# Will this change to a Trainium2 kernel pass its check?

The kernel runs 3 model parts in a row (tinyllama, hgrn, minicpm2) on the 8 cores of one Trainium2 chip. It is written with Tile and Bass and kept as a source tree under src/, which a build step joins into one file. The check builds it, runs it in the instruction-level simulator with the race detector on, and compares the outputs with a reference. The source before the change passes.

## The change

~~~diff
--- a/src/common/order.py
+++ b/src/common/order.py
@@ -25,6 +25,9 @@
 def step(*stages):
     for s in stages:
         next(s, None)
+def pause(gaps):
+    for _ in range(gaps):
+        yield
 def weave(main, *others):
     left = list(others)
     for _ in main:
--- a/src/common/pipes.py
+++ b/src/common/pipes.py
@@ -21,11 +21,10 @@
         lo = in_.base_partition()
         inst = pe.transpose(out(bank.h), in_, cx.consts.eye[lo : lo + k, lo : lo + k])
     return bank, cx.pe.tick(inst)
-def turn_out(cx, x, width, out, gains, *after, step=1):
+def turn_out(cx, x, width, out, gains, *after):
     nc, n = cx.nc, x.shape[0]
     widths = [min(128, width - 128 * b) for b in range(-(-width // 128))]
-    cols = [slice(b, width, step) if step > 1 else slice(128 * b, 128 * b + w) for b, w in enumerate(widths)]
-    bank, mark = turn(cx, [(lambda h, b=b, w=w: h[0:w, n * b : n * b + n], x[:, c]) for (b, w), c in zip(enumerate(widths), cols)], *after)
+    bank, mark = turn(cx, [(lambda h, b=b, w=w: h[0:w, n * b : n * b + n], x[:, 128 * b : 128 * b + w]) for b, w in enumerate(widths)], *after)
     cx.hold(nc.scalar, mark)
     for b, w in enumerate(widths):
         inst = nc.scalar.activation(out[0:w, n * b : n * b + n], bank.h[0:w, n * b : n * b + n], ACT.Copy, scale=gains[0:w, b : b + 1])
--- a/src/common/rows.py
+++ b/src/common/rows.py
@@ -1,22 +1,12 @@
 def plain(w, cols=None, p=128):
     src = w.rearrange("(k p) n -> p k n", p=p)
     return [(lambda t: t[:], src if cols is None else src[:, :, cols])]
-def paired(w, at, width, slab, cols=None):
+def paired(w, at, width, slab):
     v = w.rearrange("(c r) n -> r c n", r=slab)
-    if cols is not None:
-        v = v[:, :, cols]
     whole = slab // 128
     out = [(lambda t, b=b: t[:, 8 * b : 8 * b + 8, at : at + width], v[128 * b : 128 * b + 128]) for b in range(whole)]
-    rest = v[128 * whole : slab].rearrange("r (c h) n -> r h c n", h=2)
-    for h in range(2):
-        out.append((lambda t, h=h: t[64 * h : 64 * h + 64, 8 * whole : 8 * whole + 4, at : at + width], rest[:, h]))
-    return out
-def short(pieces, run=256):
-    out = []
-    for part, src in pieces:
-        for lo in range(0, src.shape[-1], run):
-            cut = lambda a, lo=lo: a[(slice(None),) * (len(a.shape) - 1) + (slice(lo, min(lo + run, a.shape[-1])),)]
-            out.append((lambda t, part=part, cut=cut: cut(part(t)), cut(src)))
+    rest = w.rearrange("(i h r) n -> i h r n", h=2, r=slab)[:, :, 128 * whole : slab, :]
+    out += [(lambda t, i=i: t[:, 8 * whole + i, at : at + width], rest[i]) for i in range(4)]
     return out
 def join_halves(cx, every, col, n, *after):
     v = every.rearrange("p (c h) f -> p c h f", h=2)
--- a/src/minicpm2/weights.py
+++ b/src/minicpm2/weights.py
@@ -1,5 +1,5 @@
 from src.common.order import Mark
-from src.common.rows import paired, plain, short
+from src.common.rows import paired, plain
 from src.common.stream import Load
 from src.common.types import ALU
 from src.minicpm2.config import BLOCKS, E, FF, FF_BLOCKS, FF_ROWS, GROUPS, N, OWN, QKV
@@ -13,7 +13,7 @@
         Load("wqkv3", [128, 12, QKV], qkv),
         Load("v3", [128, N, BLOCKS * E], cache("v_past")),
         Load("wo3", [64, 8 * GROUPS, OWN], plain(ins["w_o"], p=64)),
-        Load("wgu3", [128, 12, 2 * FF], short(paired(ins["w_gate"], 0, FF, OWN) + paired(ins["w_up"], FF, FF, OWN), 240)),
+        Load("wgu3", [128, 12, 2 * FF], paired(ins["w_gate"], 0, FF, OWN) + paired(ins["w_up"], FF, FF, OWN)),
         Load("wd3", [FF_ROWS, 32, OWN], [(lambda t: t[:].rearrange("p (c j) n -> p c (j n)", j=FF_BLOCKS), ins["w_down"].rearrange("(c p j) n -> p c (j n)", p=FF_ROWS, j=FF_BLOCKS))]),
     ]
 def vectors(ins):
@@ -22,7 +22,7 @@
     nc, ins = cx.nc, cx.inputs("minicpm2")
     sem = cx.tc.alloc_semaphore("minicpm2_rotary")
     for j, n in enumerate(("cos", "sin")):
-        nc.scalar.dma_start(out=p.cs[:, j, :], in_=ins[n].rearrange("o e -> (o e)").partition_broadcast(N)).then_inc(sem, 16)
+        nc.gpsimd.dma_start(out=p.cs[:, j, :], in_=ins[n].rearrange("o e -> (o e)").partition_broadcast(N)).then_inc(sem, 16)
     p.cs_in = Mark(sem, 32)
 def shape_rotary(cx, p):
     dve = cx.nc.vector
--- a/src/schedule.py
+++ b/src/schedule.py
@@ -2,7 +2,7 @@
 from types import SimpleNamespace
 from src.common.consts import Consts
 from src.common.context import Context
-from src.common.order import run, step, weave
+from src.common.order import pause, run, step, weave
 from src.common.pipes import warm
 from src.common.stream import Gate, Stream
 from src.common.vectors import Vectors, own_rows
@@ -24,8 +24,8 @@
     ti, hi, mi = cx.inputs("tinyllama"), cx.inputs("hgrn"), cx.inputs("minicpm2")
     cx.consts = Consts(cx)
     names, pieces = own_rows(h_weights.vectors(hi) + m_weights.vectors(mi))
-    t.vectors = h.vectors = m.vectors = Vectors(cx, "late", names, pieces, cx.nc.scalar)
-    t.own = Vectors(cx, "own_g", ["even", "odd"], t_weights.own_pieces(ti)(cx), cx.nc.gpsimd, step=2)
+    t.vectors = h.vectors = m.vectors = Vectors(cx, "late", names, pieces, cx.nc.gpsimd)
+    t.own = Vectors(cx, "own_g", ["g", "g+"], t_weights.own_pieces(cx, ti), cx.nc.gpsimd)
     t.gains = Vectors(cx, "gains", range(16), t_weights.gain_pieces(ti), cx.nc.scalar, step=4)
     gate = lambda d, i: Gate(lambda: d.get(i))
     tl, hl, ml = t_weights.loads(cx, ti), h_weights.loads(hi), m_weights.loads(mi)
@@ -49,8 +49,6 @@
     cx.consts.identity()
     t.gains.load()
     cx.consts.masks()
-    t.vectors.load(t.vectors.cleared)
-    m_weights.rotary(cx, m.p)
     cx.exchange.open()
     t.gains.turn()
     for i in three:
@@ -59,7 +57,9 @@
     projects, attends, outputs, x1s, ins, outs, y0s = ([f(cx, t, i) for i in three] for f in (t_project.project, t_attend.attend, t_output.output, t_output.finish, t_in.ffn_in, t_out.ffn_out, t_out.finish))
     t.own.load()
     t_weights.own_columns(cx, t.p)
+    t.vectors.load(t.vectors.cleared)
     h_weights.bias(cx, h.p)
+    m_weights.rotary(cx, m.p)
     warm(cx, 8, t.p.hT[0][:, 0:4, :].rearrange("p k t -> p (k t)"), *t.hT[0])
     step(*projects[:2])
     run(projects[0])
@@ -77,7 +77,7 @@
     run(outputs[2])
     step(x1s[1])
     t_in.join_columns(cx, t)
-    weave(ins[0], x1s[1], x1s[2])
+    weave(ins[0], x1s[1], pause(5), x1s[2])
     run(ins[1])
     h_weights.forget_bias(cx, h)
     m_weights.shape_rotary(cx, m.p)
--- a/src/tinyllama/entry.py
+++ b/src/tinyllama/entry.py
@@ -5,9 +5,6 @@
 def entry(cx, s, i):
     nc, p = cx.nc, s.p
     x, here = cx.stream.get(f"x{i}")
-    ss, mean, r = (p.cols[:, 3 * i + j : 3 * i + j + 1] for j in range(3))
-    m = squares(cx, p.wide_junk[:], x[:], ss, here)
-    s.r[i] = inverse_root(cx, r, mean, ss, D, m)
     s.hT[i] = []
     for half in range(2):
         k0 = 8 * half
@@ -18,5 +15,8 @@
         end = cx.dve.tick(nc.vector.tensor_tensor(p.hT[i][:, k0 : k0 + 8, :], bank.h.rearrange("p (k t) -> p k t", t=128), gain, ALU.mult))
         cx.arena.small.give(bank, end)
         s.hT[i].append(end)
-    cx.stream.free(f"x{i}", m, cx.act.now())
+    ss, mean, r = (p.cols[:, 3 * i + j : 3 * i + j + 1] for j in range(3))
+    squared = squares(cx, p.wide_junk[:], x[:], ss, here)
+    s.r[i] = inverse_root(cx, r, mean, ss, D, squared)
+    cx.stream.free(f"x{i}", m, squared)
 
--- a/src/tinyllama/output.py
+++ b/src/tinyllama/output.py
@@ -19,7 +19,7 @@
     s.x1[i] = cx.dve.tick(nc.vector.tensor_tensor(p.x1[:, i, :], bank.f[:, 0:256], p.xown[:, i, :], ALU.add))
     cx.arena.wide.give(bank, s.x1[i])
     yield
-    end = turn_out(cx, xb, 256, p.x1m[i], s.own.cols[:], b, s.own.ready, step=2)
+    end = turn_out(cx, xb, 256, p.x1m[i], s.own.cols[:], b, s.own.ready)
     s.x1_turned[i] = cx.pe.now()
     stat = squares(cx, p.junk[:], p.x1[:, i, :], p.x1m[i][:].bitcast(F32)[:, 128:129], s.x1[i])
     s.x1all[i] = cx.exchange.gather(f"x1{i}", p.x1all[i][:], p.x1m[i][:], end, stat)
--- a/src/tinyllama/weights.py
+++ b/src/tinyllama/weights.py
@@ -22,21 +22,21 @@
         Load("wd", [128, WHOLE + 1, D], [(lambda t: t[:, 0:WHOLE, :], down), (lambda t: t[0:HALF, WHOLE, :], ins["w_down"][128 * WHOLE : FF, :])]),
     ]
 def _rows_of_x1(w):
-    view = lambda rows, p: w[rows, :].rearrange("(c p j) n -> p c (j n)", p=p, j=2)
-    cut = lambda t: t[:].rearrange("p (c j) n -> p c (j n)", j=2)
-    return [
-        (lambda t: cut(t)[0:96], view(slice(0, NEXT_D), 96)),
-        (lambda t: cut(t)[96:128], view(slice(NEXT_D, D), 32)),
-    ]
+    out = [(lambda t: t[:].rearrange("p (c h) n -> p c h n", h=2)[:, :, 0], w[0:NEXT_D, :].rearrange("(c r) n -> r c n", r=NEXT)[0:128])]
+    for c in range(8):
+        near, far = NEXT * c + 128, NEXT_D + REST * c
+        pair = w[near : near + 2 * (far - near), :].rearrange("(h r) n -> h r n", h=2)[:, 0:REST, :] if near + 2 * (far - near) <= D else None
+        out += [(lambda t, c=c: t[:, 2 * c + 1], pair)] if pair is not None else [(lambda t, c=c, h=h: t[64 * h : 64 * h + 64, 2 * c + 1], w[r : r + REST, :]) for h, r in enumerate((near, far))]
+    return out
 def gain_pieces(ins):
     return [(slice(0, 4), slice(0, 512), ins["g_a"].rearrange("(g n) -> g n", g=4))]
-def own_pieces(ins):
+def own_pieces(cx, ins):
     g = ins["g_m"]
-    at = lambda cx: [
-        (0, slice(0, NEXT), lambda e: g[bass.ds(cx.pid(e) * NEXT, NEXT)]),
-        (0, slice(NEXT, OWN), lambda e: g[bass.ds(cx.pid(e) * REST + NEXT_D, REST)]),
+    return [
+        (0, slice(0, 128), lambda e: g[bass.ds(cx.pid(e) * NEXT, 128)]),
+        (1, slice(0, 64), lambda e: g[bass.ds(cx.pid(e) * NEXT + 128, 64)]),
+        (1, slice(64, 128), lambda e: g[bass.ds(cx.pid(e) * REST + NEXT_D, 64)]),
     ]
-    return at
 def own_columns(cx, p):
     pool, sem = cx.nc.gpsimd, cx.tc.alloc_semaphore("xown_in")
     x, pid = cx.inputs("tinyllama")["x"].rearrange("(i p) n -> p i n", p=T), cx.pid(cx.nc.gpsimd)
~~~

## Review

The diff moves squares() and inverse_root() behind the transposes in entry() of src/tinyllama/entry.py and changes the marks given to stream.free. Which mark does m hold after the loop, and what does each transposing half wait for?

~~~text
$ cat -n src/tinyllama/entry.py | sed -n '1,30p'
1	from src.common.norm import inverse_root, squares
2	from src.common.pipes import turn
3	from src.common.types import ALU
4	from src.tinyllama.config import D, STEP
5	def entry(cx, s, i):
6	    nc, p = cx.nc, s.p
7	    x, here = cx.stream.get(f"x{i}")
8	    ss, mean, r = (p.cols[:, 3 * i + j : 3 * i + j + 1] for j in range(3))
9	    m = squares(cx, p.wide_junk[:], x[:], ss, here)
10	    s.r[i] = inverse_root(cx, r, mean, ss, D, m)
11	    s.hT[i] = []
12	    for half in range(2):
13	        k0 = 8 * half
14	        cols = [512 * (k // STEP) + k % STEP for k in range(k0, k0 + 8)]
15	        bank, m = turn(cx, [(lambda h, k=k: h[:, 128 * k : 128 * k + 128], x[:, c : c + 512 - STEP + 1 : STEP]) for k, c in enumerate(cols)], here)
16	        gain = s.gains.cols[:, k0 : k0 + 8].unsqueeze(2).to_broadcast([128, 8, 128])
17	        cx.hold(nc.vector, m, s.gains.ready)
18	        end = cx.dve.tick(nc.vector.tensor_tensor(p.hT[i][:, k0 : k0 + 8, :], bank.h.rearrange("p (k t) -> p k t", t=128), gain, ALU.mult))
19	        cx.arena.small.give(bank, end)
20	        s.hT[i].append(end)
21	    cx.stream.free(f"x{i}", m, cx.act.now())
~~~

In src/tinyllama/entry.py, m after the loop is the mark from turn at line 15, so the changed free still gets a transposing mark plus squared; each half's turn is passed here. The entry hunk next leads to the definitions: where are squares, inverse_root, turn_out, Vectors and the stream's free defined, and who calls turn_out and Vectors?

~~~text
$ grep -rnE 'def (squares|inverse_root|turn_out|turn|own_rows|free|get|ready|tick|hold|pid|weave|own_columns|rotary|short|paired)\b|class |Vectors\(|\.own\.|turn_out\(|paired\(|cs_in|xown_in|\bsquares\(' src
src/minicpm2/output.py:16:    end = turn_out(cx, p.xb, OWN, p.xm[1], s.vectors.col("m_g_m", 2), b)
src/minicpm2/output.py:17:    stat = squares(cx, p.junk[0:N, 0:OWN], p.x1[:], p.xm[1][0:N].bitcast(F32)[:, N : N + 1], s.x1)
src/minicpm2/weights.py:10:        qkv += paired(ins[n], lo, w, OWN)
src/minicpm2/weights.py:16:        Load("wgu3", [128, 12, 2 * FF], short(paired(ins["w_gate"], 0, FF, OWN) + paired(ins["w_up"], FF, FF, OWN), 240)),
src/minicpm2/weights.py:21:def rotary(cx, p):
src/minicpm2/weights.py:26:    p.cs_in = Mark(sem, 32)
src/minicpm2/weights.py:29:    cx.hold(dve, p.cs_in)
src/minicpm2/entry.py:23:    stat = squares(cx, p.junk[0:N, 0:OWN], p.res[:], p.xm[0][0:N].bitcast(F32)[:, N : N + 1], s.res)
src/schedule.py:27:    t.vectors = h.vectors = m.vectors = Vectors(cx, "late", names, pieces, cx.nc.scalar)
src/schedule.py:28:    t.own = Vectors(cx, "own_g", ["even", "odd"], t_weights.own_pieces(ti)(cx), cx.nc.gpsimd, step=2)
src/schedule.py:29:    t.gains = Vectors(cx, "gains", range(16), t_weights.gain_pieces(ti), cx.nc.scalar, step=4)
src/schedule.py:60:    t.own.load()
src/schedule.py:72:    t.own.turn()
src/common/norm.py:2:def squares(cx, junk, x, out, *after):
src/common/norm.py:6:def inverse_root(cx, out, mean, ss, width, *after):
src/common/arena.py:12:class Bank:
src/common/arena.py:15:class Ring:
src/common/arena.py:22:class Arena:
src/common/stream.py:2:class Load:
src/common/stream.py:11:class Pad:
src/common/stream.py:14:class Gate:
src/common/stream.py:17:class Stream:
src/common/stream.py:65:    def get(self, name):
src/common/stream.py:70:    def free(self, name, *marks):
src/common/order.py:3:class Progress:
src/common/order.py:6:    def tick(self, inst):
src/common/order.py:12:class Holds:
src/common/order.py:28:def weave(main, *others):
src/common/rows.py:4:def paired(w, at, width, slab, cols=None):
src/common/rows.py:14:def short(pieces, run=256):
src/common/consts.py:5:class Consts:
src/common/vectors.py:3:class Vectors:
src/common/vectors.py:19:    def turn(self):
src/common/vectors.py:33:def own_rows(vectors):
src/common/pipes.py:15:def turn(cx, blocks, *after):
src/common/pipes.py:24:def turn_out(cx, x, width, out, gains, *after, step=1):
src/common/exchange.py:3:class Exchange:
src/common/context.py:5:class Context:
src/common/context.py:15:    def pid(self, engine):
src/tinyllama/ffn_out.py:23:    out = turn_out(cx, y, 256, p.y0m[i], s.vectors.col("h_g_a", 2), end, s.vectors.ready)
(57 lines in all)
~~~

The grep showed the late vectors and t.own built in src/schedule.py lines 27-28, and t.own loaded at line 60 and turned at line 72. Following the Vectors calls of the diff: how many increments does load issue, what do turn and cleared wait for, and how do names, step and pieces place rows of the tile?

~~~text
$ cat -n src/common/vectors.py | sed -n '1,60p'
1	from src.common.order import Mark
2	from src.common.types import ACT, F32
3	class Vectors:
4	    def __init__(self, cx, name, names, pieces, engine, step=1):
5	        self.cx, self.name, self.step, self.pieces, self.engine = cx, name, step, pieces, engine
6	        self.index, self.rows = {n: j for j, n in enumerate(names)}, len(names) // step
7	        self.stage = cx.arena.tile("const", name + "_rows", [self.rows, 128 * step])
8	        self.cols = cx.arena.tile("const", name + "_cols", [128, len(names)], F32)
9	    def clear(self):
10	        self.cleared = self.cx.pool.tick(self.cx.nc.gpsimd.memset(self.stage[:], 0.0))
11	    def load(self, *after):
12	        sem = self.cx.tc.alloc_semaphore(self.name + "_in")
13	        self.cx.hold(self.engine, *after)
14	        for rows, cols, src in self.pieces:
15	            src = src(self.engine) if callable(src) else src
16	            dst = self.stage[rows, cols] if isinstance(rows, slice) else self.stage[rows : rows + 1, cols]
17	            self.engine.dma_start(out=dst, in_=src if isinstance(rows, slice) else src.unsqueeze(0)).then_inc(sem, 16)
18	        self.mark = Mark(sem, 16 * len(self.pieces))
19	    def turn(self):
20	        cx, nc, step, n = self.cx, self.cx.nc, self.step, self.rows
21	        bank, free = cx.arena.small.take()
22	        cx.hold(nc.tensor, *free, self.mark, cx.consts.ready)
23	        for j in range(step):
24	            inst = nc.tensor.transpose(bank.h[:, 32 * j : 32 * j + n], self.stage[:, j : 128 * step : step], cx.consts.eye[0:n, 0:n])
25	        m = cx.pe.tick(inst)
26	        cx.hold(nc.scalar, m)
27	        out = self.cols[:].rearrange("p (g j) -> p j g", j=step)
28	        src = bank.h[:, 0 : 32 * step].rearrange("p (j g) -> p j g", j=step)[:, :, 0:n]
29	        self.ready = cx.act.tick(nc.scalar.activation(out, src, ACT.Copy))
30	        cx.arena.small.give(bank, self.ready)
31	    def col(self, name, count=1):
32	        return self.cols[:, self.index[name] : self.index[name] + count]
33	def own_rows(vectors):
34	    names = [n + end for n, _ in vectors for end in ("", "+")]
35	    pieces = [p for j, (_, v) in enumerate(vectors) for p in ((2 * j, slice(0, 128), v[0:128]), (2 * j + 1, slice(0, 64), v[128:192]))]
36	    return names, pieces
~~~

The diff moves the late vector load and rotary and adds pause in src/schedule.py: what surrounds those lines, and which calls stand ahead of t.own.load, own_columns, bias and rotary?

~~~text
$ cat -n src/schedule.py | sed -n '18,95p'
18	        with tc.tile_critical(name="layers", done=done):
19	            body(cx, t, h, m)
20	            finished(cx, done, h, m)
21	        stores(cx, h, m)
22	def states(cx):
23	    t, h, m = SimpleNamespace(), SimpleNamespace(), SimpleNamespace()
24	    ti, hi, mi = cx.inputs("tinyllama"), cx.inputs("hgrn"), cx.inputs("minicpm2")
25	    cx.consts = Consts(cx)
26	    names, pieces = own_rows(h_weights.vectors(hi) + m_weights.vectors(mi))
27	    t.vectors = h.vectors = m.vectors = Vectors(cx, "late", names, pieces, cx.nc.scalar)
28	    t.own = Vectors(cx, "own_g", ["even", "odd"], t_weights.own_pieces(ti)(cx), cx.nc.gpsimd, step=2)
29	    t.gains = Vectors(cx, "gains", range(16), t_weights.gain_pieces(ti), cx.nc.scalar, step=4)
30	    gate = lambda d, i: Gate(lambda: d.get(i))
31	    tl, hl, ml = t_weights.loads(cx, ti), h_weights.loads(hi), m_weights.loads(mi)
32	    t.x1all, t.y0T, h.mixed, h.x1all, h.parts, m.seen = {}, {}, {}, {}, {}, {}
33	    rotary = lambda: t_weights.rotary(cx, t.p)
34	    cx.stream = Stream(cx, [*tl[:6], rotary, *tl[6:-1], gate(t.x1all, 1), tl[-1], *hl[:-1], gate(h.mixed, 1), hl[-1], gate(h.x1all, 2), *ml[:3], gate(m.seen, "x"), *ml[3:]])
35	    t.p = t_plan.plan(cx)
36	    h.p = h_plan.plan(cx, t.p)
37	    m.p = m_plan.plan(cx, h.p)
38	    for s, names in ((t, "r hT projected turned v qkT p_read pT_read attended mixT mixed x1 x1_turned hid parts down y0 y0all"), (h, "s x1 x1_turned hid y1 y1all")):
39	        for n in names.split():
40	            setattr(s, n, {})
41	    t.glu_done, t.next = None, h.p
42	    h.y0all, h.y0T, h.y0, h.trailed, h.done, h.gate_free = t.y0all, t.y0T, t.y0, [None, None], [None, None], [None, None]
43	    m.keys = {}
44	    return t, h, m
45	def body(cx, t, h, m):
46	    three = range(3)
47	    t.vectors.clear()
48	    cx.stream.advance()
49	    cx.consts.identity()
50	    t.gains.load()
51	    cx.consts.masks()
52	    t.vectors.load(t.vectors.cleared)
53	    m_weights.rotary(cx, m.p)
54	    cx.exchange.open()
55	    t.gains.turn()
56	    for i in three:
57	        t_entry.entry(cx, t, i)
58	    t_weights.shape_rotary(cx, t.p)
59	    projects, attends, outputs, x1s, ins, outs, y0s = ([f(cx, t, i) for i in three] for f in (t_project.project, t_attend.attend, t_output.output, t_output.finish, t_in.ffn_in, t_out.ffn_out, t_out.finish))
60	    t.own.load()
61	    t_weights.own_columns(cx, t.p)
62	    h_weights.bias(cx, h.p)
63	    warm(cx, 8, t.p.hT[0][:, 0:4, :].rearrange("p k t -> p (k t)"), *t.hT[0])
64	    step(*projects[:2])
65	    run(projects[0])
66	    step(projects[2])
67	    run(projects[1])
68	    weave(attends[0], projects[2])
69	    step(attends[1], attends[1])
70	    run(outputs[0], attends[1])
71	    t.vectors.turn()
72	    t.own.turn()
73	    step(attends[2], attends[2])
74	    run(outputs[1])
75	    step(x1s[0])
76	    weave(attends[2], x1s[0])
77	    run(outputs[2])
78	    step(x1s[1])
79	    t_in.join_columns(cx, t)
80	    weave(ins[0], x1s[1], x1s[2])
81	    run(ins[1])
82	    h_weights.forget_bias(cx, h)
83	    m_weights.shape_rotary(cx, m.p)
84	    run(ins[2])
85	    run(outs[0], outs[1])
86	    step(y0s[0])
87	    weave(outs[2], y0s[0])
88	    step(y0s[1])
89	    h.glu_done = t.glu_done
90	    h.trail_free = [t.down[2]]
91	    h_gates.join_columns(cx, h)
92	    gates, h_x1s, h_ins = ([f(cx, h, i) for i in three] for f in (h_gates.gates, h_output.finish, h_in.ffn_in))
93	    part = cx.exchange.ends("part")
94	    weave(gates[0], y0s[1])
95	    step(y0s[2])
~~~

The diff changes the piece lists of the load wgu3 and of _rows_of_x1, and the marks of stream.free: how does Stream place tiles, count increments per piece, and what do get, free and a gate wait for?

~~~text
$ cat -n src/common/stream.py | sed -n '1,80p'
1	from src.common.order import Mark
2	class Load:
3	    def __init__(self, name, shape, pieces):
4	        self.name, self.shape, self.pieces = name, shape, pieces
5	        self.after, self.freed, self.mark, self.tile = [], None, None, None
6	    def bytes(self):
7	        n = 2
8	        for x in self.shape[1:]:
9	            n *= x
10	        return -(-n // 32) * 32
11	class Pad:
12	    def __init__(self, size):
13	        self.size = size
14	class Gate:
15	    def __init__(self, mark):
16	        self.mark = mark
17	class Stream:
18	    SEMS = 14
19	    def __init__(self, cx, loads):
20	        self.cx, self.queue = cx, [x for x in loads if not isinstance(x, Pad)]
21	        self.loads = {x.name: x for x in loads if isinstance(x, Load)}
22	        self.sems = [cx.tc.alloc_semaphore(f"stream{k}") for k in range(self.SEMS)]
23	        self.counts, self.sent = [0] * self.SEMS, 0
24	        size = cx.arena.end["ring"] - cx.arena.start["ring"]
25	        head, live = 0, []
26	        for x in loads:
27	            if isinstance(x, Pad):
28	                head += x.size
29	            if not isinstance(x, Load):
30	                continue
31	            if head + x.bytes() > size:
32	                head = 0
33	            lo, hi = head, head + x.bytes()
34	            x.after = [y for a, b, y in live if a < hi and lo < b]
35	            left = [(a, min(b, lo), y) for a, b, y in live if a < lo] + [(max(a, hi), b, y) for a, b, y in live if b > hi]
36	            live = left + [(lo, hi, x)]
37	            x.tile = cx.arena.tile("ring", x.name, x.shape, at=lo)
38	            head = hi
39	    def advance(self):
40	        cx, nc = self.cx, self.cx.nc
41	        while self.queue and self._may_go(self.queue[0]):
42	            x = self.queue.pop(0)
43	            if isinstance(x, Gate):
44	                cx.hold(nc.sync, x.mark())
45	                continue
46	            if callable(x):
47	                x()
48	                continue
49	            if not x.pieces:
50	                x.mark = [m for y in x.after for m in y.freed]
51	                continue
52	            k = self.sent % self.SEMS
53	            self.sent += 1
54	            if self.counts[k]:
55	                cx.hold(nc.sync, Mark(self.sems[k], self.counts[k]))
56	            for y in x.after:
57	                cx.hold(nc.sync, *y.freed)
58	            for part, source in x.pieces:
59	                source = source(nc.sync) if callable(source) else source
60	                nc.sync.dma_start(out=part(x.tile), in_=source).then_inc(self.sems[k], 16)
61	                self.counts[k] += 16
62	            x.mark = Mark(self.sems[k], self.counts[k])
63	    def _may_go(self, x):
64	        return x.mark() is not None if isinstance(x, Gate) else callable(x) or all(y.freed is not None for y in x.after)
65	    def get(self, name):
66	        self.advance()
67	        x = self.loads[name]
68	        assert x.mark is not None, f"{name} has not been sent for"
69	        return x.tile, x.mark
70	    def free(self, name, *marks):
71	        self.loads[name].freed = marks
72	        self.advance()
~~~

Vectors.load for the late vectors holds its engine on the cleared mark before its DMAs (src/common/vectors.py line 13), and Stream.free hands the marks to the later loads placed over its ring bytes, on the sync queue. The diff drops step= and cols=, and not all earlier hits were printed: which callers and readers of turn_out, paired, own_pieces, x1m, x1all and the moved names exist?

~~~text
$ grep -rnE 'step=|paired\(|short\(|_rows_of_x1|turn_out|own_pieces|x1m\b|x1all|\.own\b|xown|p\.cs\b|"cs"|cs_in|wide_junk' src
src/minicpm2/output.py:2:from src.common.pipes import chain, turn_out
src/minicpm2/output.py:16:    end = turn_out(cx, p.xb, OWN, p.xm[1], s.vectors.col("m_g_m", 2), b)
src/minicpm2/output.py:18:    s.x1all = cx.exchange.gather("x13", p.xall[1][:], p.xm[1][:], end, stat)
src/minicpm2/values.py:8:    new = cx.dve.tick(nc.vector.tensor_scalar(p.new[:], cx.consts.own[:], p.p[:, PAST : PAST + 1], None, ALU.mult))
src/minicpm2/plan.py:7:    p.cs = tile("const", "cs3", [N, 2, 32])
src/minicpm2/weights.py:10:        qkv += paired(ins[n], lo, w, OWN)
src/minicpm2/weights.py:16:        Load("wgu3", [128, 12, 2 * FF], short(paired(ins["w_gate"], 0, FF, OWN) + paired(ins["w_up"], FF, FF, OWN), 240)),
src/minicpm2/weights.py:25:        nc.scalar.dma_start(out=p.cs[:, j, :], in_=ins[n].rearrange("o e -> (o e)").partition_broadcast(N)).then_inc(sem, 16)
src/minicpm2/weights.py:26:    p.cs_in = Mark(sem, 32)
src/minicpm2/weights.py:29:    cx.hold(dve, p.cs_in)
src/minicpm2/weights.py:31:        cx.dve.tick(dve.tensor_copy(p.cos[:, 32 * h : 32 * h + 32], p.cs[:, 0, :]))
src/minicpm2/weights.py:32:        p.ready = cx.dve.tick(dve.tensor_scalar(p.sin[:, 32 * h : 32 * h + 32], p.cs[:, 1, :], (-1.0, 1.0)[h], None, ALU.mult))
src/minicpm2/ffn.py:12:    joined = join_halves(cx, x[:], N, N, s.x1all)
src/minicpm2/ffn.py:13:    r = gathered_root(cx, p.cols[0:N, 0:3], x[:], 8, D, N, s.x1all)
src/minicpm2/ffn.py:17:        m = cx.pe.tick(chain(cx, bank.f[0:N, 0:FF], [(t, w[:, k, FF * h : FF * h + FF]) for k, t in enumerate(operand(x))], {0: [*free, here, s.x1all], 8: [joined]}))
src/schedule.py:28:    t.own = Vectors(cx, "own_g", ["even", "odd"], t_weights.own_pieces(ti)(cx), cx.nc.gpsimd, step=2)
src/schedule.py:29:    t.gains = Vectors(cx, "gains", range(16), t_weights.gain_pieces(ti), cx.nc.scalar, step=4)
src/schedule.py:32:    t.x1all, t.y0T, h.mixed, h.x1all, h.parts, m.seen = {}, {}, {}, {}, {}, {}
src/schedule.py:34:    cx.stream = Stream(cx, [*tl[:6], rotary, *tl[6:-1], gate(t.x1all, 1), tl[-1], *hl[:-1], gate(h.mixed, 1), hl[-1], gate(h.x1all, 2), *ml[:3], gate(m.seen, "x"), *ml[3:]])
src/schedule.py:60:    t.own.load()
src/schedule.py:72:    t.own.turn()
src/schedule.py:113:    cx.arena.retire([*t.p.mixed, *t.p.x1all, t.p.wide_junk, *h.p.y0T, *h.p.x1all], cx.progress())
src/common/rows.py:4:def paired(w, at, width, slab, cols=None):
src/common/rows.py:14:def short(pieces, run=256):
src/common/consts.py:11:        self.own = tile("const", "own", [72, 24], F32)
src/common/consts.py:27:        self.own_in = self.load(self.own, np.arange(72)[:, None] // 3 == np.arange(24)[None, :])
src/common/vectors.py:4:    def __init__(self, cx, name, names, pieces, engine, step=1):
src/common/pipes.py:24:def turn_out(cx, x, width, out, gains, *after, step=1):
src/tinyllama/ffn_out.py:2:from src.common.pipes import turn_out
src/tinyllama/ffn_out.py:23:    out = turn_out(cx, y, 256, p.y0m[i], s.vectors.col("h_g_a", 2), end, s.vectors.ready)
src/tinyllama/output.py:2:from src.common.pipes import turn_out
src/tinyllama/output.py:16:    cx.hold(nc.vector, m, p.xown_in, s.x1_turned.get(i - 2))
src/tinyllama/output.py:18:    b = cx.dve.tick(nc.vector.tensor_tensor(xb[:], bank.f[:, 0:256], p.xown[:, i, :], ALU.add))
src/tinyllama/output.py:19:    s.x1[i] = cx.dve.tick(nc.vector.tensor_tensor(p.x1[:, i, :], bank.f[:, 0:256], p.xown[:, i, :], ALU.add))
src/tinyllama/output.py:22:    end = turn_out(cx, xb, 256, p.x1m[i], s.own.cols[:], b, s.own.ready, step=2)
src/tinyllama/output.py:24:    stat = squares(cx, p.junk[:], p.x1[:, i, :], p.x1m[i][:].bitcast(F32)[:, 128:129], s.x1[i])
src/tinyllama/output.py:25:    s.x1all[i] = cx.exchange.gather(f"x1{i}", p.x1all[i][:], p.x1m[i][:], end, stat)
src/tinyllama/plan.py:6:    p.cs = tile("const", "cs", [128, 3, 2, 32])
src/tinyllama/plan.py:23:    p.x1m = [tile("flow", f"x1m{i}", [128, 258]) for i in three]
src/tinyllama/plan.py:26:    p.xown = tile("flow", "xown", [128, 3, 256])
(70 lines in all)
~~~

turn_out takes step=2 at src/tinyllama/output.py line 22, and the diff drops it there; 30 further hits were not printed. The hunk of order.py adds pause beside weave: how do hold, tick, step, run and weave treat same-engine marks and unfinished generators?

~~~text
$ cat -n src/common/order.py | sed -n '1,45p'
1	from collections import namedtuple
2	Mark = namedtuple("Mark", "sem value")
3	class Progress:
4	    def __init__(self, tc, name):
5	        self.sem, self.count = tc.alloc_semaphore(name), 0
6	    def tick(self, inst):
7	        inst.then_inc(self.sem, 1)
8	        self.count += 1
9	        return Mark(self.sem, self.count)
10	    def now(self):
11	        return Mark(self.sem, self.count) if self.count else None
12	class Holds:
13	    def __init__(self):
14	        self.passed = {}
15	    def __call__(self, engine, *marks):
16	        for m in marks:
17	            if m is None or self.passed.get((engine.engine, m.sem.name), 0) >= m.value:
18	                continue
19	            engine.wait_ge(m.sem, m.value)
20	            self.passed[engine.engine, m.sem.name] = m.value
21	def run(*stages):
22	    for s in stages:
23	        for _ in s:
24	            pass
25	def step(*stages):
26	    for s in stages:
27	        next(s, None)
28	def weave(main, *others):
29	    left = list(others)
30	    for _ in main:
31	        while left:
32	            if next(left[0], left) is left:
33	                left.pop(0)
34	                continue
35	            break
36	    run(*left)
~~~

Holds.__call__ waits on a mark of the same engine too (src/common/order.py lines 15-20), and weave runs leftovers to their end (line 36). From entry.py lines 9-10: which engine and instructions do squares and inverse_root use, and which mark do they return?

~~~text
$ grep -rnE '.*' src/common/norm.py
1:from src.common.types import ACT, ALU, AX, EPS, F32
2:def squares(cx, junk, x, out, *after):
3:    cx.hold(cx.nc.scalar, cx.squared, *after)
4:    cx.squared = cx.act.tick(cx.nc.scalar.activation(junk, x, ACT.Square, accum_out=out))
5:    return cx.squared
6:def inverse_root(cx, out, mean, ss, width, *after):
7:    nc, n = cx.nc, out.shape[0]
8:    cx.hold(nc.vector, *after)
9:    m = cx.dve.tick(nc.vector.tensor_scalar(mean, ss, 1.0 / width, EPS, ALU.mult, ALU.add))
10:    cx.hold_pool(m, cx.consts.ready)
11:    return cx.pool.tick(nc.gpsimd.tensor_tensor(out, mean, cx.consts.minus_half[0:n], ALU.pow))
12:def gathered_root(cx, cols, every, slots, width, n, *after):
13:    nc = cx.nc
14:    pitch = every.shape[2] // 2
15:    parts = every[0:n].rearrange("p c f -> p (c f)").bitcast(F32).rearrange("p (c f) -> p f c", f=pitch)[:, pitch - 1, 0:slots]
16:    cx.hold(nc.vector, *after)
17:    m = cx.dve.tick(nc.vector.tensor_reduce(cols[:, 0:1], parts, AX.X, ALU.add))
18:    return inverse_root(cx, cols[:, 2:3], cols[:, 1:2], cols[:, 0:1], width, m)
19:def row(cx, out, scale, *after):
20:    nc = cx.nc
21:    bank, free = cx.arena.small.take()
22:    cx.hold(nc.tensor, *free, cx.consts.ready, *after)
23:    m = cx.pe.tick(nc.tensor.matmul(bank.f[:, 0:128], scale.to_broadcast([128, 128]), cx.consts.eye32[:], start=True, stop=True))
24:    cx.hold(nc.scalar, m)
25:    end = cx.act.tick(nc.scalar.activation(out, bank.f[:, 0:128], ACT.Copy))
26:    cx.arena.small.give(bank, end)
27:    return end
~~~

squares runs one ScalarE activation and returns its own mark (norm.py lines 3-5), so PE mark m and squared cover both reads of x by entry. The weave hunk and output.py line 22 lead here: which banks and marks does finish hold across its yields, and what runs in its last step?

~~~text
$ cat -n src/tinyllama/output.py | sed -n '1,32p'
1	from src.common.norm import squares
2	from src.common.pipes import turn_out
3	from src.common.reduce import add_parts, groups_of, send_partial
4	from src.common.types import ALU, F32
5	from src.tinyllama.config import NEXT, REST, T
6	def output(cx, s, i):
7	    p = s.p
8	    w, here = cx.stream.get("wo")
9	    lhs = [p.mixT[i][:, 128 * k : 128 * k + 128] for k in range(2)]
10	    s.mixed[i] = yield from send_partial(cx, f"mix{i}", p.stage[i % 2], p.mixed[i], groups_of(NEXT, REST), lhs, [w[:, k, :] for k in range(2)], here, s.mixT[i], *cx.exchange.ends(f"mix{i - 2}"))
11	    if i == 2:
12	        cx.stream.free("wo", cx.pe.now())
13	def finish(cx, s, i):
14	    nc, p = cx.nc, s.p
15	    bank, m = add_parts(cx, p.mixed[i], slice(0, T), s.mixed[i])
16	    cx.hold(nc.vector, m, p.xown_in, s.x1_turned.get(i - 2))
17	    xb = p.xb[i % 2]
18	    b = cx.dve.tick(nc.vector.tensor_tensor(xb[:], bank.f[:, 0:256], p.xown[:, i, :], ALU.add))
19	    s.x1[i] = cx.dve.tick(nc.vector.tensor_tensor(p.x1[:, i, :], bank.f[:, 0:256], p.xown[:, i, :], ALU.add))
20	    cx.arena.wide.give(bank, s.x1[i])
21	    yield
22	    end = turn_out(cx, xb, 256, p.x1m[i], s.own.cols[:], b, s.own.ready, step=2)
23	    s.x1_turned[i] = cx.pe.now()
24	    stat = squares(cx, p.junk[:], p.x1[:, i, :], p.x1m[i][:].bitcast(F32)[:, 128:129], s.x1[i])
25	    s.x1all[i] = cx.exchange.gather(f"x1{i}", p.x1all[i][:], p.x1m[i][:], end, stat)
~~~

finish gives its wide bank back before its yield (output.py lines 20-21) and takes none across it; line 25 fills s.x1all[i]. Following weave(ins[0], x1s[1], pause(5), x1s[2]) from schedule.py line 80: which rows of x1all does ffn_in pair with the wgu chunks, and how many yields and banks does it have?

~~~text
$ cat -n src/tinyllama/ffn_in.py | sed -n '1,60p'
1	from src.common.glu import glu_columns
2	from src.common.norm import gathered_root, row
3	from src.common.pipes import chain
4	from src.tinyllama.config import D, FF, HALF, T, WHOLE
5	def join_columns(cx, s):
6	    half, room = cx.stream.get("gu_half")
7	    for j, n in enumerate(("w_gate", "w_up")):
8	        w, here = cx.stream.get(n)
9	        cx.hold_pool(here, *room)
10	        s.half = cx.pool.tick(cx.nc.gpsimd.tensor_copy(half[:, :, HALF * j : HALF * j + HALF], w[:, :, 128 * WHOLE : FF]))
11	def _block(cx, s, b):
12	    if b == 2 * WHOLE:
13	        half, _ = cx.stream.get("gu_half")
14	        return (lambda k: half[:, k, :]), s.half
15	    w, here = cx.stream.get(("w_gate", "w_up")[b % 2])
16	    c = 128 * (b // 2)
17	    return (lambda k: w[:, k, c : c + 128]), here
18	def ffn_in(cx, s, i):
19	    nc, p = cx.nc, s.p
20	    x, arrived = p.x1all[i], s.x1all[i]
21	    cols = p.cols[:, 24 + 3 * (i % 2) : 27 + 3 * (i % 2)]
22	    r = gathered_root(cx, cols, x[:], 8, D, 128, arrived)
23	    x_tiles = [x[:, k // 2, T * (k % 2) : T * (k % 2) + T] for k in range(16)]
24	    g, u, rest = (cx.arena.wide.take() for _ in range(3))
25	    marks = {}
26	    for b in range(2 * WHOLE + 1):
27	        block, here = _block(cx, s, b)
28	        (bank, free), at = ((g, u)[b % 2], b // 2) if b < 8 else (rest, b - 8)
29	        waits = [*free, here, arrived]
30	        marks[b] = cx.pe.tick(chain(cx, bank.f[:, T * at : T * at + T], [(block(k), x_tiles[k]) for k in range(16)], {0: waits}))
31	        if b == 1:
32	            line = row(cx, p.row[i][:], cols[:, 2:3], r)
33	        if b == 7:
34	            blocks = lambda v: v.rearrange("p (b t) -> p b t", t=T)
35	            read, s.glu_done = glu_columns(cx, p.glu, blocks(p.hid[i][:, 0:512]), blocks(g[0].f), blocks(u[0].f), p.row[i][:], 4, 128, marks[7], line, s.glu_done)
36	            cx.arena.wide.give(g[0], read)
37	            cx.arena.wide.give(u[0], read)
38	        if b < 2 * WHOLE:
39	            yield
40	    if i == 2:
41	        for load in ("w_gate", "w_up", "gu_half"):
42	            cx.stream.free(load, marks[2 * WHOLE])
43	    f, hid, one = rest[0].f, p.hid[i], lambda v: v.unsqueeze(1)
44	    glu_columns(cx, p.glu, one(hid[:, 512:640]), one(f[:, 0:128]), one(f[:, 128:256]), p.row[i][:], 1, 128, marks[10], line, s.glu_done)
45	    read, s.glu_done = glu_columns(cx, p.glu, one(hid[0:64, 640:768]), one(f[0:64, 256:384]), one(f[64:128, 256:384]), p.row[i][:], 1, 64, cx.dve.now())
46	    cx.arena.wide.give(rest[0], read)
47	    s.hid[i] = s.glu_done
~~~

x_tiles[k] is column block k%2 of core k//2 (ffn_in.py line 23), which matches chunks 2c and 2c+1 of the changed _rows_of_x1; the first step of x1s[2] falls at the sixth yield, after b=5. paired now sends a [2,64,n] source to a [128,n] part: does dma_start in lib refuse unequal shapes?

~~~text
$ grep -rnE 'def dma_start|shape mismatch|same (shape|number of elements)|out\.shape (!=|==)|(assert|if) .*in_\.shape|def (balance|_?balance_aps?|dma_balance)|num_elem.*(==|!=)|not_same_shape|\.size\(\) (==|!=)' lib/concourse
(library or docs, not printed)
~~~

The grep pointed to balance_aps at lib/concourse/ap_utils_rust.pyi line 35 and to no shape refusal of dma_start among its printed lines, so the [2,64,n] source against a [128,n] part stays open. For that piece of paired: what does lib/concourse/bass.py compare of a DMA's two sides, shape or size of the access patterns?

~~~text
$ grep -rnE 'balance_aps|def .*dma|assert.*(out|in_|dst|src)[a-z_]*\.(shape|size|ndim|num_elem|free_size|dtype)|(size|shape|elements).*(mismatch|must|match|equal)' lib/concourse/bass.py
(library or docs, not printed)
~~~

Those lines of lib/concourse/bass.py hold no shape comparison for a plain dma_start, so whether a [2,64,n] source may fill a [128,n] part stays open; their sizes are equal and a refusal weighs less than acceptance. The marks, layouts and weave order that were read show no other fault. Does the changed kernel pass the check?

## Verdict

1. Entry: squares moves behind the transposes. The loop's m is a PE mark of the last turn, and squared is the mark of the ScalarE read of x (norm.py 3-5). free hands both to later loads (stream.py 56-57), so the overwrite stays ordered.
2. Late vectors: scalar waited on the memset before its DMAs. Now gpsimd does, and Holds waits on its own engine's marks (order.py 15-20). turn still waits for all pieces (vectors.py 18, 22).
3. Own gains: three pieces write both 128-column rows, so nothing unwritten is transposed. Columns g and g+ follow the blocks of turn_out.
4. Weights: chunks 2c and 2c+1 hold rows of core c in the order that ffn_in.py 23 reads. The paired branch never applies there: near + 2(far - near) = 2944 - 64c, with NEXT 192 and REST 64 (likely values, config unread), exceeds 2048.
5. pause(5): x1s[2] starts at the sixth yield, with g, u and rest still held, as at the first yield before. finish gives its bank back before yielding, and weave runs leftovers to their end. The arena was not read.
6. Rotary: the issuing engine changes and the call moves behind the entries and the late load; the DVE still waits for cs_in, and cs3 lies in const.
7. The heaviest risk is paired's [2,64,n] source into [128,n]: the rows agree, but acceptance of unequal shapes stays open, likely fine. The kernel likely passes.

Forecast: passes.

## The check

~~~text
tile_stack_tinyllama_hgrn_minicpm2.py: 44 modules, 1441 lines
Relative error of output 0 in the simulator: 4.346e-03
Relative error of output 1 in the simulator: 6.054e-03
Relative error of output 2 in the simulator: 5.971e-03
1 passed
~~~

## What the pass rests on

The changed kernel passed, so accepting paired's unequal shapes is settled for this run. The entry hunk leaves the ScalarE read of x guarded at free by squared alone, now that act.now() is gone. From the tinyllama loads in the diff: which loads follow x0 to x2 in the ring, with which shapes and in which order?

~~~text
$ cat -n src/tinyllama/weights.py | sed -n '1,60p'
1	from concourse import bass
2	from src.common.order import Mark
3	from src.common.rows import plain
4	from src.common.stream import Load, Pad
5	from src.common.types import ALU
6	from src.tinyllama.config import D, FF, HALF, KEYS, NEXT, NEXT_D, OWN, QUERY, REST, STEP, T, TILES, WHOLE
7	def loads(cx, ins):
8	    x = [Load(f"x{i}", [128, D], [(lambda t: t[:], ins["x"][T * i : T * i + T, :])]) for i in range(TILES)]
9	    view = lambda n: ins[n].rearrange("(g p j) n -> p g (j n)", p=128, j=STEP)
10	    qkv = [Load(n, [128, 16, w], [(lambda t: t[:].rearrange("p (g j) n -> p g (j n)", j=STEP), view(n))]) for n, w in (("w_q", QUERY), ("w_k", KEYS), ("w_v", KEYS))]
11	    gu = [Load(n, [128, 16, FF], _rows_of_x1(ins[n])) for n in ("w_gate", "w_up")]
12	    down = ins["w_down"][0 : 128 * WHOLE, :].rearrange("(k p) n -> p k n", p=128)
13	    return [
14	        x[0],
15	        *qkv,
16	        x[1],
17	        x[2],
18	        Load("wo", [128, 2, D], plain(ins["w_o"])),
19	        Pad(5632),
20	        *gu,
21	        Load("gu_half", [128, 16, 2 * HALF], []),
22	        Load("wd", [128, WHOLE + 1, D], [(lambda t: t[:, 0:WHOLE, :], down), (lambda t: t[0:HALF, WHOLE, :], ins["w_down"][128 * WHOLE : FF, :])]),
23	    ]
24	def _rows_of_x1(w):
25	    out = [(lambda t: t[:].rearrange("p (c h) n -> p c h n", h=2)[:, :, 0], w[0:NEXT_D, :].rearrange("(c r) n -> r c n", r=NEXT)[0:128])]
26	    for c in range(8):
27	        near, far = NEXT * c + 128, NEXT_D + REST * c
28	        pair = w[near : near + 2 * (far - near), :].rearrange("(h r) n -> h r n", h=2)[:, 0:REST, :] if near + 2 * (far - near) <= D else None
29	        out += [(lambda t, c=c: t[:, 2 * c + 1], pair)] if pair is not None else [(lambda t, c=c, h=h: t[64 * h : 64 * h + 64, 2 * c + 1], w[r : r + REST, :]) for h, r in enumerate((near, far))]
30	    return out
31	def gain_pieces(ins):
32	    return [(slice(0, 4), slice(0, 512), ins["g_a"].rearrange("(g n) -> g n", g=4))]
33	def own_pieces(cx, ins):
34	    g = ins["g_m"]
35	    return [
36	        (0, slice(0, 128), lambda e: g[bass.ds(cx.pid(e) * NEXT, 128)]),
37	        (1, slice(0, 64), lambda e: g[bass.ds(cx.pid(e) * NEXT + 128, 64)]),
38	        (1, slice(64, 128), lambda e: g[bass.ds(cx.pid(e) * REST + NEXT_D, 64)]),
39	    ]
40	def own_columns(cx, p):
41	    pool, sem = cx.nc.gpsimd, cx.tc.alloc_semaphore("xown_in")
42	    x, pid = cx.inputs("tinyllama")["x"].rearrange("(i p) n -> p i n", p=T), cx.pid(cx.nc.gpsimd)
43	    pool.dma_start(out=p.xown[:, :, 0:NEXT], in_=x[:, :, bass.ds(pid * NEXT, NEXT)]).then_inc(sem, 16)
44	    pool.dma_start(out=p.xown[:, :, NEXT:OWN], in_=x[:, :, bass.ds(pid * REST + NEXT_D, REST)]).then_inc(sem, 16)
45	    p.xown_in = Mark(sem, 32)
46	def rotary(cx, p):
47	    ins, sem = cx.inputs("tinyllama"), cx.tc.alloc_semaphore("tinyllama_rotary")
48	    for j, n in enumerate(("cos", "sin")):
49	        cx.nc.sync.dma_start(out=p.cs[:, :, j, :], in_=ins[n].rearrange("(i p) e -> p i e", p=128)).then_inc(sem, 16)
50	    p.cs_in = Mark(sem, 32)
51	def shape_rotary(cx, p):
52	    dve = cx.nc.vector
53	    cx.hold(dve, p.cs_in)
54	    for h in range(2):
55	        cx.dve.tick(dve.tensor_copy(p.cos[:, :, 32 * h : 32 * h + 32], p.cs[:, :, 0, :]))
56	        p.ready = cx.dve.tick(dve.tensor_scalar(p.sin[:, :, 32 * h : 32 * h + 32], p.cs[:, :, 1, :], (-1.0, 1.0)[h], None, ALU.mult))
~~~

weights.py shows the order of loads after x0 to x2 but not the ring size, so their overlap with x stays open; inverse_root already puts gpsimd after squared. The late vectors move to gpsimd, past the entries, and turn reads their rows behind self.mark (vectors.py line 22). Which other lines wait for such a mark or touch the stage rows?

~~~text
$ grep -rnE 'vectors\.mark|own\.mark|gains\.mark|self\.mark|vectors\.stage|own\.stage|self\.stage|vectors\.ready|own\.ready|vectors\.(load|turn|clear)|own\.(load|turn)|_rows"' src
src/schedule.py:47:    t.vectors.clear()
src/schedule.py:58:    t.own.load()
src/schedule.py:60:    t.vectors.load(t.vectors.cleared)
src/schedule.py:71:    t.vectors.turn()
src/schedule.py:72:    t.own.turn()
src/common/stream.py:5:        self.after, self.freed, self.mark, self.tile = [], None, None, None
src/common/stream.py:16:        self.mark = mark
src/common/vectors.py:7:        self.stage = cx.arena.tile("const", name + "_rows", [self.rows, 128 * step])
src/common/vectors.py:10:        self.cleared = self.cx.pool.tick(self.cx.nc.gpsimd.memset(self.stage[:], 0.0))
src/common/vectors.py:16:            dst = self.stage[rows, cols] if isinstance(rows, slice) else self.stage[rows : rows + 1, cols]
src/common/vectors.py:18:        self.mark = Mark(sem, 16 * len(self.pieces))
src/common/vectors.py:22:        cx.hold(nc.tensor, *free, self.mark, cx.consts.ready)
src/common/vectors.py:24:            inst = nc.tensor.transpose(bank.h[:, 32 * j : 32 * j + n], self.stage[:, j : 128 * step : step], cx.consts.eye[0:n, 0:n])
src/tinyllama/ffn_out.py:23:    out = turn_out(cx, y, 256, p.y0m[i], s.vectors.col("h_g_a", 2), end, s.vectors.ready)
src/tinyllama/output.py:22:    end = turn_out(cx, xb, 256, p.x1m[i], s.own.cols[:], b, s.own.ready)
src/hgrn/weights.py:23:    cx.hold(cx.nc.vector, s.vectors.ready)
~~~

The 16 lines printed show one hold on self.mark, at src/common/vectors.py line 22, and the transposing read of the stage at line 24; both moved or changed loads, late and own_g, are turned at schedule.py lines 71 and 72. Without that wait for these two, while gains with step 4 keeps it, does the race detector report the stage rows?

The PE wait on self.mark in Vectors.turn (src/common/vectors.py line 22) orders the gpsimd DMA writes of the stage rows of late and own_g before the PE transposes at line 24. The change sends the late rows from gpsimd after the entries, nearer to turn, and gives own_g three pieces. Without the wait for vectors of step 1, no line that was read orders those writes before the transposes, so the kernel should fail with a data race on late_rows or own_g_rows.

~~~diff
--- a/src/common/vectors.py
+++ b/src/common/vectors.py
@@ -19,7 +19,7 @@
     def turn(self):
         cx, nc, step, n = self.cx, self.cx.nc, self.step, self.rows
         bank, free = cx.arena.small.take()
-        cx.hold(nc.tensor, *free, self.mark, cx.consts.ready)
+        cx.hold(nc.tensor, *free, self.mark if step > 1 else None, cx.consts.ready)
         for j in range(step):
             inst = nc.tensor.transpose(bank.h[:, 32 * j : 32 * j + n], self.stage[:, j : 128 * step : step], cx.consts.eye[0:n, 0:n])
         m = cx.pe.tick(inst)
~~~

Data race: the race detector should report a RaceCondition between a gpsimd DMA write into late_rows, or likely own_g_rows, and the PE transpose at src/common/vectors.py line 24; the build itself should succeed.

~~~text
tile_stack_tinyllama_hgrn_minicpm2.py: 44 modules, 1441 lines
E   concourse.bass_interp.WorkerRaceCondition: Worker process crashed during simulation: 1 (exit code 1), 2 (exit code 1), 3 (exit code 1), 4 (exit code 1), 5 (exit code 1), 6 (exit code 1), 7 (exit code 1), 8 (exit code 1)
E   Worker 1 raised bass_rust.RaceCondition: Single-core race (core 0)
E   READ(timed_kernel/late_rows_100) without proper synchronization with prior op WRITE(timed_kernel/late_rows_100) that updates late_in to 16, but this READ only waited on late_in >= 0. The prior op is SDMA packets on SWDGE queue 0 (qPoolDynamic) engines 0,1,2,3,4,5,6,7,8,9,10,11,12,13,14,15 (#5 on engine 0).
E   Prior Instruction I-430 :  PL DMACopy out=[dt.bfloat16@timed_kernel/late_rows_100_set:[[128, 1], [8, 16], [1, 8]]] in=[dt.bfloat16@hgrn_g_a_set:[[8, 16], [1, 1], [1, 8]]] queue=qPoolDynamic mode=Copy oob_is_err=True cce_op=AluOpType.bypass single_packet=False ant_dge_precooked=False  update:S[late_in]+=16 layer=timed_kernel
E   Current Instruction I-849 :  PE Matmult out=[dt.bfloat16@bank0_set:[[1024, 128], [1, 12]]] in=[dt.bfloat16@timed_kernel/eye_95_set:[[128, 12], [1, 12]], dt.bfloat16@timed_kernel/late_rows_100_set:[[128, 12], [1, 128]]] start_tensor_calc=True stop_tensor_calc=True is_transpose=True tile_size=(32, 128) tile_position=(0, 0)  update:S[pe]++1 layer=timed_kernel
E   Prior WRITE AP: PhysicalAccessPattern(ap=[[128, 1], [8, 16], [1, 8]], offset=0, dtype=dt.bfloat16, dynamic_ap_info=None, memref='timed_kernel/late_rows_100', memsetref='timed_kernel/late_rows_100_set', shape_register=None, bass_ap=None)
E   Current READ AP: PhysicalAccessPattern(ap=[[128, 12], [1, 128]], offset=0, dtype=dt.bfloat16, dynamic_ap_info=None, memref='timed_kernel/late_rows_100', memsetref='timed_kernel/late_rows_100_set', shape_register=None, bass_ap=None)
E   Shadow view of prior WRITE:224
E   Shadow view of current READ:4
E   Prior Instruction Traceback:
E     File "test_sim_stack_tinyllama_hgrn_minicpm2.py", line 1161, in test_tile_stack_tinyllama_hgrn_minicpm2
E       _rtest()
E     File "test_sim_stack_tinyllama_hgrn_minicpm2.py", line 867, in test_tile_stack_tinyllama_hgrn_minicpm2
E       _ret = tile_stack_tinyllama_hgrn_minicpm2_kernel(tc, ins, outs)
E     File "src/main.py:6, in tile_stack_tinyllama_hgrn_minicpm2_kernel
E       schedule__build(tc, ins, outs)
E     File "src/schedule.py:19, in schedule__build
E       schedule__body(cx, t, h, m)
E     File "src/schedule.py:60, in schedule__body
E       t.vectors.load(t.vectors.cleared)
E     File "src/common/vectors.py:17, in load
E       self.engine.dma_start(out=dst, in_=src if isinstance(rows, slice) else src.unsqueeze(0)).then_inc(sem, 16)
E   Current Instruction Traceback:
E     File "test_sim_stack_tinyllama_hgrn_minicpm2.py", line 1161, in test_tile_stack_tinyllama_hgrn_minicpm2
E       _rtest()
E     File "test_sim_stack_tinyllama_hgrn_minicpm2.py", line 867, in test_tile_stack_tinyllama_hgrn_minicpm2
E       _ret = tile_stack_tinyllama_hgrn_minicpm2_kernel(tc, ins, outs)
E     File "src/main.py:6, in tile_stack_tinyllama_hgrn_minicpm2_kernel
E       schedule__build(tc, ins, outs)
E     File "src/schedule.py:19, in schedule__build
E       schedule__body(cx, t, h, m)
E     File "src/schedule.py:71, in schedule__body
E       t.vectors.turn()
E     File "src/common/vectors.py:24, in turn
E       inst = nc.tensor.transpose(bank.h[:, 32 * j : 32 * j + n], self.stage[:, j : 128 * step : step], cx.consts.eye[0:n, 0:n])
E   caused by RuntimeError: in instruction I-849: OpDebugInfo(OpDebugInfoData { op_name: None, tensorizer_id: None, filename: Some("tile_stack_tinyllama_hgrn_minicpm2.py"), lineno: Some(315), bass_funcname: Some("common_vectors__Vectors.turn"), kernel_name: Some("test_tile_stack_tinyllama_hgrn_minicpm2:timed_kernel"), 
E   (The other workers' errors are in this exception's `raised`, and on stderr.)
1 failed
~~~

## Why

The change moves the late vectors from the scalar queue to gpsimd and behind the entries, but Vectors.turn in src/common/vectors.py still makes the PE hold self.mark, the late_in count of all pieces, before it transposes late_rows. The run without that hold for vectors of step 1 failed with a RaceCondition on late_rows between a DMA on qPoolDynamic and the PE transpose, which had waited only for late_in >= 0. The runs do not isolate the other parts: the marks given to stream.free, the new row layouts, pause(5), the moved rotary loads, or the wait of own_g, which the same edit dropped and the printed report does not name. To carry away: the sources in which the PE held late_in before the late transposes passed, and the one without the step-1 holds raced on late_rows.

Read before the verdict: src/tinyllama/entry.py:1-30, src/common/vectors.py:1-60, src/schedule.py:18-95, src/common/stream.py:1-80, src/common/order.py:1-45, src/tinyllama/output.py:1-32, src/tinyllama/ffn_in.py:1-60.
